# Will this change to a Trainium2 kernel pass its check?

The kernel runs 3 model parts in a row (vith, minicpm2, bitnet) on the 8 cores of one Trainium2 chip. It is written with Tile and Bass and kept as a source tree under src/, which a build step joins into one file. The check builds it, runs it in the instruction-level simulator with the race detector on, and compares the outputs with a reference. The source before the change passes.

## The change

~~~diff
--- a/src/common/exchange.py
+++ b/src/common/exchange.py
@@ -10,6 +10,11 @@
 def _move(k, out, calls, how):
     got = next(k.slots)
     n = sum(k.cc.remote_dma_broadcast_einops(dst, src, remote_sem=got, **{how: pattern}) for dst, src, pattern in calls)
+    k.nth = getattr(k, "nth", -1) + 1
+    if k.nth in (0, 1, 2, 4, 6, 7, 10):
+        with k.tc.tile_critical(name=f"probe{k.nth}", done={}):
+            for v in range(2, n + 1, 2):
+                k.nc.sync.wait_ge(got.sem, v)
     k.cc.wait_inc(got, n, acquire=[out])
 def gather(k, out, mine):
     _move(k, out, [(out, mine, "R p f -> S p R f")], "repeat")
~~~

## Review

The change adds, inside _move of src/common/exchange.py, critical sections in which the sync engine waits on even values of the received semaphore. Which files make up src/, so that the callers of _move and the slot setup can be found?

~~~text
$ wc -l src/*
    1 src/NAME
   15 src/bitnet/cache.py
   22 src/bitnet/config.py
   20 src/bitnet/down.py
   24 src/bitnet/mix.py
   36 src/bitnet/mlp.py
   32 src/bitnet/norms.py
   20 src/bitnet/oproj.py
   67 src/bitnet/plan.py
   19 src/bitnet/product.py
   19 src/bitnet/qkv.py
   27 src/bitnet/rope.py
   71 src/bitnet/scores.py
   15 src/bitnet/tables.py
   11 src/bitnet/views.py
  206 src/build.py
   77 src/common/arena.py
   75 src/common/attention.py
   13 src/common/banks.py
   30 src/common/consts.py
   31 src/common/cut.py
   35 src/common/exchange.py
   11 src/common/hw.py
   22 src/common/kernel.py
   41 src/common/matmul.py
   80 src/common/norm.py
   15 src/common/partial.py
   19 src/common/parts.py
   18 src/common/residual.py
   17 src/common/rows.py
   41 src/common/section.py
   54 src/common/stream.py
   35 src/common/vectors.py
   20 src/main.py
   44 src/minicpm2/attention.py
   14 src/minicpm2/config.py
   62 src/minicpm2/mlp.py
   25 src/minicpm2/norms.py
   13 src/minicpm2/oproj.py
   28 src/minicpm2/output.py
   75 src/minicpm2/plan.py
   64 src/minicpm2/qkv.py
   33 src/minicpm2/tables.py
  146 src/schedule.py
   33 src/vith/attention.py
   10 src/vith/config.py
   36 src/vith/embed.py
   30 src/vith/mlp.py
   23 src/vith/norms.py
   14 src/vith/oproj.py
   14 src/vith/output.py
   55 src/vith/plan.py
   49 src/vith/qkv.py
 2007 total
~~~

The listing showed 53 entries, with src/common/exchange.py at 35 lines and three model folders: bitnet, minicpm2 and vith. What does the whole of exchange.py do with slots, remote broadcasts and wait_inc, and which functions call _move?

~~~text
$ cat -n src/common/exchange.py | sed -n '1,35p'
1	from contextlib import contextmanager
2	from src.common.hw import CORES, GROUP
3	SEMS = 48
4	@contextmanager
5	def opened(k, receivers):
6	    outs = [(k.sb[r] if isinstance(r, str) else r)[:] for r in receivers]
7	    with k.tc.collective(replica_groups=GROUP, shared_outs=outs, sems=SEMS) as k.cc:
8	        k.slots = iter(k.cc.sems)
9	        yield
10	def _move(k, out, calls, how):
11	    got = next(k.slots)
12	    n = sum(k.cc.remote_dma_broadcast_einops(dst, src, remote_sem=got, **{how: pattern}) for dst, src, pattern in calls)
13	    k.cc.wait_inc(got, n, acquire=[out])
14	def gather(k, out, mine):
15	    _move(k, out, [(out, mine, "R p f -> S p R f")], "repeat")
16	def swap(k, out, parts):
17	    _move(k, out, [(out, parts, "R p S f -> S p R f")], "rearrange")
18	def rows_everywhere(k, out, rows, parts):
19	    calls, at = [], 0
20	    for part in parts:
21	        calls.append((out[part.cols, :], rows[at : at + part.width, :], "R p f -> S (R p) f"))
22	        at += part.width
23	    _move(k, out, calls, "repeat")
24	def sequences_to_owner(k, mine, qkv, q_cols):
25	    q_end = CORES * q_cols
26	    q = mine[:, 0:q_end].rearrange("a (r f) -> a r f", r=CORES)
27	    kv = mine[:, q_end:].rearrange("a (c r f) -> a c r f", c=2, r=CORES)
28	    _move(k, mine, [
29	        (q, qkv[:, 0:q_cols], "R (S a) f -> S a R f"),
30	        (kv, qkv[:, q_cols:].rearrange("n (c f) -> n c f", c=2), "R (S a) c f -> S a c R f"),
31	    ], "rearrange")
32	def rows_to_owner(k, mine, cols):
33	    _move(k, mine, [(mine.rearrange("a (r f) -> a r f", r=CORES), cols, "R (S a) f -> S a R f")], "rearrange")
34	def columns_to_owner(k, mine, rows):
35	    _move(k, mine, [(mine, rows, "R a (S f) -> S (R a) f")], "rearrange")
~~~

The file listing shows src/main.py at 20 lines. Which models does main.py select, and where are the kernel object and its slots made?

~~~text
$ cat -n src/main.py | sed -n '1,20p'
1	from src.bitnet import plan as bitnet
2	from src.common import consts, exchange, norm, vectors
3	from src.common.arena import Arena
4	from src.common.hw import BF16
5	from src.common.kernel import Kernel
6	from src.common.stream import Stream
7	from src.minicpm2 import plan as minicpm2
8	from src.schedule import STAGES, run
9	from src.vith import plan as vith
10	RECEIVERS = ("v_hall", "v_rs", "m_hall", "m_rs", "b_hall", "b_mine", "b_xs", "b_hidall", "b_outall", "m_rowsall")
11	def input_shard_spec():
12	    return {**vith.SHARDS, **minicpm2.SHARDS, **bitnet.SHARDS}
13	def tile_stack_vith_minicpm2_bitnet_kernel(tc, ins, outs):
14	    nc = tc.nc
15	    arena = Arena(nc, consts.ENTRIES + vectors.ENTRIES + norm.ENTRIES + vith.ENTRIES + minicpm2.ENTRIES + bitnet.ENTRIES, vith.SPLITS | minicpm2.SPLITS | bitnet.SPLITS, STAGES)
16	    k = Kernel(tc, ins, outs, arena)
17	    k.dram = {"v_out": nc.dram_tensor("v_out", [512, 1280], BF16, addr_space="Shared"), "m_out": nc.dram_tensor("m_out", [512, 1536], BF16, addr_space="Shared")}
18	    receivers = [name for name in arena.sb if name.startswith(RECEIVERS)]
19	    with tc.manual_schedule(), exchange.opened(k, [*receivers, *k.dram.values()]):
20	        run(k, Stream(k, vith.LOADS + bitnet.KEYS + minicpm2.LOADS + bitnet.LOADS, STAGES))
~~~

main.py line 19 uses manual_schedule, and line 6 imports Stream from src/common/stream.py. What do the sync engine's waits in stream.py cover, and would a probe wait ahead of them on the sync queue hold back loads?

~~~text
$ cat -n src/common/stream.py | sed -n '1,54p'
1	from src.common.arena import Split
2	from src.common.section import section
3	RING = 6
4	class Load:
5	    def __init__(self, name, src, stage, view=lambda t: t[:], cut=1, piece=0):
6	        self.name, self.src, self.stage, self.view, self.cut, self.piece = name, src, stage, view, cut, piece
7	    def pieces(self):
8	        return [(self, i) for i in range(self.cut)]
9	    def operands(self, k, i):
10	        buffer, src = k.sb[self.name], self.src(k)
11	        if isinstance(buffer, Split):
12	            dst = self.view(buffer.pieces[self.piece + i])
13	            return dst, src if self.cut == 1 else src[:, i * dst.shape[1] : (i + 1) * dst.shape[1]], (self.name, self.piece + i)
14	        dst = self.view(buffer)
15	        if self.cut == 1:
16	            return dst, src, self.name
17	        n = dst.shape[1]
18	        lo, hi = i * n // self.cut, (i + 1) * n // self.cut
19	        return dst[:, lo:hi], src[:, lo:hi], self.name
20	class Stream:
21	    def __init__(self, k, loads, stages):
22	        self.k, self.stages = k, stages
23	        self.queue = [piece for load in loads for piece in load.pieces()]
24	        self.issued, self.counts = 0, {}
25	        self.ring = [k.tc.alloc_semaphore(f"load{i}") for i in range(RING)]
26	    def _issue(self):
27	        k, (load, i) = self.k, self.queue.pop(0)
28	        assert self.stages.index(load.stage) <= self.stages.index(k.stage), f"{load.name} is not due in {k.stage}"
29	        if self.counts.get("section") is not k.done:
30	            self.counts = {"section": k.done}
31	        slot = self.issued % RING
32	        sem, before = self.ring[slot], self.counts.get(slot, 0)
33	        if before:
34	            k.nc.sync.wait_ge(sem, before)
35	        dst, src, thing = load.operands(k, i)
36	        k.nc.sync.dma_start(dst, src).then_inc(sem, 16)
37	        self.counts[slot] = before + 16
38	        k.done.setdefault((sem, before + 16), []).extend(t[:] for t in k.sb.tensors(thing))
39	        self.issued += 1
40	    def now(self, count):
41	        for _ in range(count):
42	            with section(self.k, f"load_{self.issued}"):
43	                self._issue()
44	    def beside(self, count, each=1, behind="pe"):
45	        k = self.k
46	        line = getattr(k, behind)
47	        while not line.count:
48	            yield
49	        while count > 0:
50	            k.nc.sync.wait_ge(line.sem, line.count)
51	            for _ in range(min(each, count)):
52	                self._issue()
53	            count -= each
54	            yield
~~~

The source of exchange.py line 13 calls wait_inc of the collective context. Which lines of lib/ define wait_inc and remote_dma_broadcast_einops?

~~~text
$ grep -rnE 'def wait_inc|def remote_dma_broadcast|def collective|def tile_critical|def manual_schedule|class .*Collective' lib/concourse
(library or docs, not printed)
~~~

The last grep pointed to lib/concourse/tile.py line 727 for wait_inc and line 952 for the broadcast. The change sets no done entry. Hazards so far: sync blocking ahead of loads, counts reached by another exchange, a probe left unordered with the sender, and semaphore clears. What does wait_inc wait for?

~~~text
$ cat -n lib/concourse/tile.py | sed -n '680,759p'
(library or docs, not printed)
~~~

Lines 737 to 754 of lib/concourse/tile.py say that wait_inc declares the gain and, on a slot that is not kept and without block_collective, executes nothing; on this core, later accesses to the buffers in acquire, reads as well as writes, are held until the arrivals are in, and so are writes to an SBUF write block common to those buffers. The likely strongest hazard is now an intermediate count that several senders' increments can meet. The earlier grep pointed to lib/concourse/tile.py line 952 for the broadcast. What does that broadcast return?

~~~text
$ cat -n lib/concourse/tile.py | sed -n '952,1028p'
(library or docs, not printed)
~~~

Line 1009 of lib/concourse/tile.py shows the count comes from remote_sem_inc, without its value; the raise per sender was not shown there. Which lines in docs describe tile_critical with done, and intermediate counts?

~~~text
$ grep -rnE 'tile_critical|done=|remote_wait_inc|intermediate|wait_ge' docs
(library or docs, not printed)
~~~

The docs grep pointed to docs/trainium-docs/programming-models/02-tile.md lines 118 to 162, where a body is raw Bass and done values count from the section entry. Which drains, barriers or added counts apply to a body with an empty done that waits on an unlisted semaphore?

~~~text
$ cat -n docs/trainium-docs/programming-models/02-tile.md | sed -n '116,172p'
(library or docs, not printed)
~~~

The page says that done drops the entry wait and the drain, apart from the cases at its lines 159 and 160, and that for a listed semaphore Tile raises the values of the wait_ge calls in the body by what the semaphore had counted when the section was entered; the probe lists none, so no such count is added to its values, and the ordering is shared between Tile and the kernel. The earlier grep put TileCollectiveContext at lib/concourse/tile.py line 603. What does its text say about the slots and waits on them?

~~~text
$ cat -n lib/concourse/tile.py | sed -n '603,681p'
(library or docs, not printed)
~~~

The class text says that the token keeps the collective's ready signal, transfers and wait markers in program order on the Pool queue; its lines 653 to 654 concern slots given as local_sem: once a wait_inc that Pool does not execute has named such a slot, the kernel is to send nothing further on it, because a later send could be done early and fill that count. The detector's rule is not named there. On queue order, which lines of docs say whether manual_schedule keeps the traced order of instructions on each queue?

~~~text
$ grep -rnE manual_schedule docs
(library or docs, not printed)
~~~

Line 184 of 02-tile.md says that a region without named engines keeps each engine's written order, and main.py line 19 names none, so the probe keeps its written place among the sync engine's instructions. For the partial counts, the earlier docs grep pointed to docs/trainium-docs/engines/05-dma-engines.md line 152, on intermediate values and on two transfers that share one semaphore. What does that page say of such a wait?

~~~text
$ cat -n docs/trainium-docs/engines/05-dma-engines.md | sed -n '140,165p'
(library or docs, not printed)
~~~

The page says of a DMA's semaphore that a value below 16 does not show which bytes have landed, and that with two DMAs in flight on one semaphore a wait can pass before the earlier one has fully landed, since completions of the later one fill the count. The detector's rule and the raise per sender stay open. Does the check reject the probe's intermediate waits as a semaphore race?

## Verdict

1. The change adds sync waits at 2, 4 and so on up to n on the slot of seven exchanges, between the send and wait_inc, in a tile_critical with an empty done.
2. Before, exchange.py line 13 alone announced n; by lib/concourse/tile.py lines 737 to 754 the marker, on a slot that is not kept and without block_collective, executes nothing, while later accesses on this core to the acquired buffers, among other things, are held until the arrivals are in.
3. Deadlock: main.py line 19 opens manual_schedule without engines, and 02-tile.md line 184 says each engine then keeps its written order. Each probe is written after its own send, so it can delay the stream's sync loads but likely does not wait on later work of its queue. A cycle is unlikely.
4. Memory: the probe names no tile, allocates nothing and leaves k.done alone, so stream.py lines 29 to 38 keep their counts. wait_inc still acquires out, so data order is unchanged.
5. Semaphore: each exchange broadcasts, in one or more calls, to one slot on the receiving cores, so arrivals of different cores likely raise the same slot without mutual order. A wait below n can then be met by any sender's increments; 05-dma-engines.md line 152 tells of something similar for two DMAs in flight that share a semaphore.
6. Open: the size of remote_sem_inc and the detector's rule were not shown. The intermediate waits weigh most, and they likely end in a semaphore race.

Forecast: semaphore race.

## The check

~~~text
tile_stack_vith_minicpm2_bitnet.py: 51 modules, 1858 lines
E   concourse.bass_interp.WorkerRaceCondition: Worker process crashed during simulation: 1 (exit code 1), 2 (exit code 1), 3 (exit code 1), 5 (exit code 1), 7 (exit code 1)
E   Worker 1 raised bass_rust.SemaphoreRace: SP (I-483) waits for semaphore $113 collective_0_88 >= 2, which can be met by core 1 (I-475) (incremented it to 2) and also by core 0 (I-475) (incremented it to 6): on hardware the wait may pass after either.
E   (The other workers' errors are in this exception's `raised`, and on stderr.)
1 failed
~~~

## Finding the cause

The check rejected the intermediate wait at 2: worker 1 reports SP waiting for semaphore $113 at 2 or more, met by core 1 to 2 and by core 0 to 6. Which waits do the other crashed workers name in check.log, and do they include values above 2 or other slots?

~~~text
$ grep -rnE 'SemaphoreRace|RaceCondition' check.log
32:bass_rust.SemaphoreRace: core 2 (I-475) increments semaphore 113:collective_0_88 from 2 to 4 and is ordered neither after SP (I-483)'s wait for it >= 2 nor after core 1 (I-475) (incremented it to 2), which that wait counted: on hardware it may land first and be what that wait saw instead.
46:bass_rust.SemaphoreRace: SP (I-483) waits for semaphore $113 collective_0_88 >= 2, which can be met by core 1 (I-475) (incremented it to 2) and also by core 4 (I-475) (incremented it to 4): on hardware the wait may pass after either.
62:bass_rust.SemaphoreRace: core 1 (I-475) increments semaphore 113:collective_0_88 from 2 to 4 and is ordered neither after SP (I-483)'s wait for it >= 2 nor after core 2 (I-475) (incremented it to 2), which that wait counted: on hardware it may land first and be what that wait saw instead.
76:bass_rust.SemaphoreRace: SP (I-483) waits for semaphore $113 collective_0_88 >= 2, which can be met by core 1 (I-475) (incremented it to 2) and also by core 0 (I-475) (incremented it to 6): on hardware the wait may pass after either.
92:bass_rust.SemaphoreRace: core 1 (I-475) increments semaphore 113:collective_0_88 from 2 to 4 and is ordered neither after SP (I-483)'s wait for it >= 2 nor after core 6 (I-475) (incremented it to 2), which that wait counted: on hardware it may land first and be what that wait saw instead.
106:E   concourse.bass_interp.WorkerRaceCondition: Worker process crashed during simulation: 1 (exit code 1), 2 (exit code 1), 3 (exit code 1), 5 (exit code 1), 7 (exit code 1)
107:E   Worker 1 raised bass_rust.SemaphoreRace: SP (I-483) waits for semaphore $113 collective_0_88 >= 2, which can be met by core 1 (I-475) (incremented it to 2) and also by core 0 (I-475) (incremented it to 6): on hardware the wait may pass after either.
~~~

The log shows five crashed workers, each naming I-483 at 2 or more on slot collective_0_88, with I-475 of several cores as unordered increments by steps of 2. None of these lines names a wait for a later value or on another slot. The patch keeps one sync wait, for the announced total n. Does the check accept the probe when its wait is for the whole count?

The message names SP instruction I-483, which waits for slot collective_0_88 to be at least 2, and I-475, the broadcast of each core, which raises that slot on its receivers. On worker 1 core 1 raised it to 2 and core 0 raised it to 6; in check.log line 32, core 2 raised it from 2 to 4. Nothing orders these senders, so any of them can be the one that meets the wait at 2. The change set this off with its loop in _move, range(2, n + 1, 2), whose body is wait_ge(got.sem, v). Each exchange takes a fresh slot at exchange.py line 11, and n is the sum of the increments of its calls, so a wait at n needs every arrival.

~~~diff
--- a/src/common/exchange.py
+++ b/src/common/exchange.py
@@ -13,8 +13,7 @@
     k.nth = getattr(k, "nth", -1) + 1
     if k.nth in (0, 1, 2, 4, 6, 7, 10):
         with k.tc.tile_critical(name=f"probe{k.nth}", done={}):
-            for v in range(2, n + 1, 2):
-                k.nc.sync.wait_ge(got.sem, v)
+            k.nc.sync.wait_ge(got.sem, n)
     k.cc.wait_inc(got, n, acquire=[out])
 def gather(k, out, mine):
     _move(k, out, [(out, mine, "R p f -> S p R f")], "repeat")
~~~

The build likely succeeds and the 8 cores likely run to the end without a semaphore race, because a wait at n needs every arrival. The outputs likely match the reference, since the probe changes no data.

~~~text
tile_stack_vith_minicpm2_bitnet.py: 51 modules, 1857 lines
Relative error of output 0 in the simulator: 3.357e-03
Relative error of output 1 in the simulator: 3.805e-03
Relative error of output 2 in the simulator: 6.495e-03
1 passed
~~~

## Why

In src/common/exchange.py the change made the sync engine wait on the receive slot of seven exchanges at 2, 4 and so on up to n. Broadcasts of several cores raise such a slot, and the messages show them unordered: on worker 1, SP instruction I-483 waited for collective_0_88 to reach 2, which core 1 could meet by raising it to 2 and core 0 by raising it to 6. That run ended in SemaphoreRace. With each loop replaced by one wait at n, the check passed. The printed SemaphoreRace lines all name that slot and a wait at 2, so the runs do not isolate the higher values or the other probes. In these runs, a sync wait for part of a slot's count from unordered senders failed, while counting the slot to its announced total n held.

Read before the verdict: src/common/exchange.py:1-35, src/main.py:1-20, src/common/stream.py:1-54, lib/concourse/tile.py:680-759, lib/concourse/tile.py:952-1028, docs/trainium-docs/programming-models/02-tile.md:116-172, lib/concourse/tile.py:603-681, docs/trainium-docs/engines/05-dma-engines.md:140-165.
